# Will this change to a Trainium2 kernel pass its check?

The kernel runs 3 model parts in a row (retnet, t5enc, opt) on the 8 cores of one Trainium2 chip. It is written with Tile and Bass and kept as a source tree under src/, which a build step joins into one file. The check builds it, runs it in the instruction-level simulator with the race detector on, and compares the outputs with a reference. The source before the change passes.

## The change

~~~diff
--- a/src/common/arena.py
+++ b/src/common/arena.py
@@ -7,7 +7,7 @@
     ("recv1", 12288),
     ("send", 15360),
     ("resid", 6144),
-    ("norm", 16448),
+    ("norm", 17984),
     ("act", 30720),
     ("att", 21504),
     ("const", 6144),
--- a/src/common/boundary.py
+++ b/src/common/boundary.py
@@ -24,6 +24,8 @@
     def send(self, g, tile):
         self.counts[g] = self.env.exchange.scatter(self.recv[g], tile.rearrange("p s i t -> p s (i t)"), self.slots[g])
         self.sent[g] = self.env.loom.clock
+        if g == self.groups - 1:
+            self.env.stream.hold()
     def rows(self, g):
         return slice(g * self.per, (g + 1) * self.per)
     def add_to(self, x, bias, after):
--- a/src/common/gather.py
+++ b/src/common/gather.py
@@ -5,6 +5,5 @@
     out, slot = flat.rearrange("p (r f) -> p r f", r=CORES), env.exchange.slot()
     count = env.exchange.gather(out, mine.rearrange("p k t -> p (k t)"), slot)
     env.exchange.arrived(slot, count, out)
-    env.stream.yield_to(env.hidden[chunk.home])
     return Gathered(flat.rearrange("p (r k t) -> p r k t", r=CORES, k=KT), chunk)
 
--- a/src/common/outputs.py
+++ b/src/common/outputs.py
@@ -1,6 +1,7 @@
 from src.common.kinds import BF16, CORES, KT, MODEL, P
-ROUNDED, ROWS = 10816, 12352
-LANDING_US = 10.0
+ROWS = 13888
+LANDING_US = 12.0
+PITCH = MODEL + 64
 def emit(env, index, chunk, y, bank):
     nc, own = env.nc, chunk.own
     rows = env.arena.sbuf("norm", [own, MODEL], BF16, ROWS)
@@ -15,10 +16,10 @@
     return env.loom.spawn(ship(env, index, chunk, rows))
 def ship(env, index, chunk, rows):
     landing, slot = env.landing[index][chunk.index], env.exchange.slot()
-    place = landing.rearrange("(j r t) f -> r j t f", r=CORES, j=chunk.tiles)
+    place = landing[:, :MODEL].rearrange("(j r t) f -> r j t f", r=CORES, j=chunk.tiles)
     count = env.exchange.to_root([(lambda rank: place[rank], rows, slot)])
     yield LANDING_US
     with env.tc.If(env.pid == 0):
         env.exchange.arrived(slot, count, landing)
-        env.nc.gpsimd.dma_start(out=env.outs[index][chunk.cols, :], in_=landing)
+        env.nc.gpsimd.dma_start(out=env.outs[index][chunk.cols, :], in_=landing[:, :MODEL])
 
--- a/src/common/residual.py
+++ b/src/common/residual.py
@@ -1,9 +1,9 @@
 from src.common.kinds import BF16, F32, KT, P
-from src.common.outputs import ROUNDED
+ROUNDED = 10816
 def streams(env, chunks):
     return [env.arena.sbuf("resid", [P, KT, c.own], F32, c.index * 3072) for c in chunks]
 def rounded(env, chunk, x):
-    y = env.arena.sbuf("norm", [P, KT, chunk.own], BF16, ROUNDED)
+    y = env.arena.sbuf("norm", [P, KT, chunk.own], BF16, ROUNDED + 1536 * chunk.index)
     env.nc.vector.tensor_copy(y, x)
     return y
 
--- a/src/common/settle.py
+++ b/src/common/settle.py
@@ -1,5 +1,4 @@
 from src.common.gather import gather
-from src.common.outputs import emit
 from src.common.residual import rounded
 class Turn:
     def __init__(self):
@@ -15,9 +14,11 @@
     norm = make_norm(x)
     yield from boundary.add_to(x, bias, norm.group)
     mine = yield from norm.finish()
+    hidden = gather(env, boundary.chunk, mine)
+    env.stream.release(env.hidden[boundary.chunk.home])
     env.turn.leave()
-    return gather(env, boundary.chunk, mine)
-def to_layer(env, boundary, x, bias, index, make_norms, bank):
+    return hidden
+def to_layer(env, boundary, x, bias, make_norms):
     yield from env.turn.take()
     yield from boundary.add_to(x, bias, None)
     y, hidden = rounded(env, boundary.chunk, x), []
@@ -25,7 +26,7 @@
         norm = make_norm()
         norm.group(slice(0, 16))
         hidden.append(gather(env, chunk, (yield from norm.finish())))
-    yield from emit(env, index, boundary.chunk, y, bank)
+    env.stream.release(env.hidden[boundary.chunk.home] if hidden else None)
     env.turn.leave()
-    return hidden
+    return y, hidden
 
--- a/src/common/stream.py
+++ b/src/common/stream.py
@@ -1,7 +1,7 @@
 from src.common.arena import REGIONS
 from src.common.kinds import BF16, P
 RING_BYTES = dict(REGIONS)["ring"]
-LANES = 10
+LANES = 3
 DONE = 16
 class Load:
     def __init__(self, src, cols):
@@ -27,7 +27,7 @@
 class Stream:
     def __init__(self, env, loads):
         self.env, self.waiting, self.live, self.head, self.count = env, list(loads), [], 0, 0
-        self.behind = None
+        self.held, self.behind = 0, None
         self.lanes = [env.tc.alloc_semaphore(f"weights{i}") for i in range(LANES)]
     def room(self, need):
         if not self.live:
@@ -39,7 +39,7 @@
             return 0 if need <= tail else None
         return self.head if self.head + need <= tail else None
     def pump(self, most=None):
-        while self.waiting and most != 0 and (at := self.room(self.waiting[0].nbytes)) is not None:
+        while self.waiting and not self.held and most != 0 and (at := self.room(self.waiting[0].nbytes)) is not None:
             most = None if most is None else most - 1
             load = self.waiting.pop(0)
             load.at, self.head = at, at + load.nbytes
@@ -56,8 +56,11 @@
                 nc.sync.keepalive_nop([nc.sync.lower_ap(self.behind)])
             nc.sync.dma_start(out=load.tile, in_=load.view()).then_inc(lane, DONE)
         self.behind = None
-    def yield_to(self, tile):
-        self.behind = tile
+    def hold(self):
+        self.held += 1
+    def release(self, tile):
+        self.held, self.behind = self.held - 1, tile
+        self.pump()
     def free(self, load):
         load.freed = True
         while self.live and self.live[0].freed:
--- a/src/opt/layer.py
+++ b/src/opt/layer.py
@@ -43,5 +43,5 @@
         x, bias = self.x[c.index], self.vec("b_down")
         if self.layer + 1 < LAYERS:
             return to_hidden(self.env, self.second[c.index], x, bias, lambda x: self.norm(c, self.layer + 1, "a"))
-        return to_layer(self.env, self.second[c.index], x, bias, 2, lambda y: [], OUT_BANK)
+        return to_layer(self.env, self.second[c.index], x, bias, lambda y: [])
 
--- a/src/retnet/layer.py
+++ b/src/retnet/layer.py
@@ -58,5 +58,5 @@
         def norms(y):
             env.nc.vector.tensor_copy(x, y)
             return [(c, lambda: Rms(env, x, c.own, self.gain("t5enc_g_a"), None, EPS, NORM_BANK))]
-        return to_layer(env, self.second[c.index], x, None, 0, norms, OUT_BANK)
+        return to_layer(env, self.second[c.index], x, None, norms)
 
--- a/src/schedule.py
+++ b/src/schedule.py
@@ -4,8 +4,9 @@
 from src.common.consts import Consts
 from src.common.env import Env
 from src.common.exchange import Exchange
-from src.common.kinds import BF16, CORES, ENGINES, KT, MODEL, P
+from src.common.kinds import BF16, CORES, ENGINES, KT, P
 from src.common.loom import Loom
+from src.common.outputs import PITCH, emit
 from src.common.settle import Turn
 from src.common.stream import Stream
 from src.common.tokens import LONG, SHORT
@@ -23,7 +24,7 @@
         flat = lambda name: arena.sbuf(name, [P, CORES * KT * 48], BF16)
         env.hidden, env.recv = [flat(f"hidden{c}") for c in range(2)], [flat(f"recv{c}") for c in range(2)]
         chunks = (LONG, LONG, SHORT)
-        env.landing = [[env.nc.dram_tensor(f"rows{i}_{c.index}", [c.width, MODEL], BF16)[:, :] for c in chunks[i]] for i in range(3)]
+        env.landing = [[env.nc.dram_tensor(f"rows{i}_{c.index}", [c.width, PITCH], BF16)[:, :] for c in chunks[i]] for i in range(3)]
         receives = [*env.hidden, *env.recv, *(t for pair in env.landing for t in pair)]
         env.exchange = stack.enter_context(Exchange(tc, receives, slots=80))
         stack.enter_context(tc.manual_schedule(engines=ENGINES))
@@ -77,12 +78,16 @@
     a, b = LONG
     t5 = T5enc(env, weights[0], x)
     side = Banks(env.arena, (6, 7))
-    hid = loom.join(done_a)[0]
+    y = [None, None]
+    y[0], (hid,) = loom.join(done_a)
     for part in "kvq":
         loom.run(t5.project(a, hid, part, env.banks))
-    hid = loom.join(done_b)[0]
+    y[1], (hid,) = loom.join(done_b)
+    t5.load_bias()
     for part in "kv":
         loom.run(t5.project(b, hid, part, env.banks))
+    for c in LONG:
+        loom.spawn(emit(env, 0, c, y[c.index], 7))
     loom.braid((t5.attend(a), 20), (t5.project(b, hid, "q", side), 6.3))
     attend = t5.attend(b)
     out = t5.project_out(a, side)
@@ -94,12 +99,16 @@
     to_b = loom.spawn(t5.settle(b))
     loom.run(t5.gated(a, loom.join(to_a), env.banks), t5.down(a, env.banks))
     done_a = loom.spawn(t5.finish(a))
-    loom.run(t5.gated(b, loom.join(to_b), env.banks))
-    opt_layers(env, weights[1:], t5, done_a)
-def opt_layers(env, weights, t5, done):
+    gated = t5.gated(b, loom.join(to_b), env.banks)
+    loom.some(gated, 4)
+    y, hidden = loom.join(done_a)
+    loom.some(gated, 2)
+    loom.spawn(emit(env, 1, a, y, 7))
+    loom.run(gated)
+    opt_layers(env, weights[1:], t5, hidden)
+def opt_layers(env, weights, t5, hidden):
     loom = env.loom
     a, b = SHORT
-    hidden = loom.join(done)
     bufs = opt_plan.Buffers(env)
     filler = t5.down(LONG[1], env.banks)
     first, second = (Opt(env, i, weights[i], t5.opt_x, bufs) for i in range(2))
@@ -112,13 +121,15 @@
     loom.run(first.project_out(b))
     to_b = loom.spawn(first.settle(b))
     loom.run(filler)
-    loom.spawn(t5.finish(LONG[1]))
+    last = loom.spawn(t5.finish(LONG[1]))
     hidden = mlp(loom, first, (to_a, to_b))
+    loom.spawn(emit(env, 1, LONG[1], loom.join(last)[0], 3))
     tasks = []
     for c in SHORT:
         loom.run(all_parts(second, c, loom.join(hidden[c.index])), second.attend(c), second.project_out(c))
         tasks.append(loom.spawn(second.settle(c)))
-    mlp(loom, second, tasks)
+    for c, task in zip(SHORT, mlp(loom, second, tasks)):
+        loom.spawn(emit(env, 2, c, loom.join(task)[0], 3))
     while loom.tasks:
         loom.join(loom.tasks[0])
 def all_parts(opt, c, hidden):
--- a/src/t5enc/bias.py
+++ b/src/t5enc/bias.py
@@ -7,7 +7,7 @@
     for h in range(HEADS):
         row = src[h : h + 1, :]
         windows = bass.AP(tensor=row.tensor, offset=row.offset, ap=[[1, P], [1, BIAS_COLS]])
-        env.nc.scalar.dma_start(out=bufs.bias[:, h, :], in_=windows)
+        env.nc.sync.dma_start(out=bufs.bias[:, h, :], in_=windows)
 def window(bufs, h, query_tile, first, width):
     at = 640 - query_tile * P + first
     return bufs.bias[:, h, at : at + width]
--- a/src/t5enc/layer.py
+++ b/src/t5enc/layer.py
@@ -16,8 +16,9 @@
         self.env, self.w, self.x, self.bufs = env, weights, x, Buffers(env)
         self.evac, self.opt_x = Evac(env.nc), [None, None]
         self.first, self.second = [None, None], [None, None]
-        bias.load(env, self.bufs)
         self.soft = attend.softmax(env, self.bufs)
+    def load_bias(self):
+        bias.load(self.env, self.bufs)
     def project(self, c, hidden, part, banks):
         last, h = c is CHUNKS[-1], self.bufs.heads
         if part == "q":
@@ -41,7 +42,7 @@
         acts = [self.bufs.hid[c.index][:, e, :] for e in range(HIDDEN // P)]
         return partial_sums(self.env, self.w.down, acts, b, banks, self.evac, c is CHUNKS[-1])
     def finish(self, c):
-        return to_layer(self.env, self.second[c.index], self.x[c.index], None, 1, self.opt_norms if c.index == 0 else lambda y: [], OUT_BANK)
+        return to_layer(self.env, self.second[c.index], self.x[c.index], None, self.opt_norms if c.index == 0 else lambda y: [])
     def opt_norms(self, y):
         env, out = self.env, []
         for s in SHORT:
~~~

## Review

No result has been printed yet. The change touches the arena, the weight stream, the outputs and the schedule. The second part of src/schedule.py holds the schedule from the t5enc part on. Which tasks and banks are in use there when the moved emits would run?

~~~text
$ cat -n src/schedule.py | sed -n '72,135p'
72	    loom.run(ret.up(b, loom.join(to_b)), ret.down(b))
73	    done_b = loom.spawn(ret.finish(b))
74	    t5enc_then_opt(env, weights[1:], ret.x, done_a, done_b)
75	def t5enc_then_opt(env, weights, x, done_a, done_b):
76	    loom = env.loom
77	    a, b = LONG
78	    t5 = T5enc(env, weights[0], x)
79	    side = Banks(env.arena, (6, 7))
80	    hid = loom.join(done_a)[0]
81	    for part in "kvq":
82	        loom.run(t5.project(a, hid, part, env.banks))
83	    hid = loom.join(done_b)[0]
84	    for part in "kv":
85	        loom.run(t5.project(b, hid, part, env.banks))
86	    loom.braid((t5.attend(a), 20), (t5.project(b, hid, "q", side), 6.3))
87	    attend = t5.attend(b)
88	    out = t5.project_out(a, side)
89	    for _ in range(8):
90	        loom.some(out, 2)
91	        loom.some(attend, 1)
92	    to_a = loom.spawn(t5.settle(a))
93	    loom.run(out, attend, t5.project_out(b, side))
94	    to_b = loom.spawn(t5.settle(b))
95	    loom.run(t5.gated(a, loom.join(to_a), env.banks), t5.down(a, env.banks))
96	    done_a = loom.spawn(t5.finish(a))
97	    loom.run(t5.gated(b, loom.join(to_b), env.banks))
98	    opt_layers(env, weights[1:], t5, done_a)
99	def opt_layers(env, weights, t5, done):
100	    loom = env.loom
101	    a, b = SHORT
102	    hidden = loom.join(done)
103	    bufs = opt_plan.Buffers(env)
104	    filler = t5.down(LONG[1], env.banks)
105	    first, second = (Opt(env, i, weights[i], t5.opt_x, bufs) for i in range(2))
106	    for part in "kvq":
107	        loom.run(first.project(a, hidden[0], part))
108	    loom.braid((first.attend(a), 8), (all_parts(first, b, hidden[1]), 6.3))
109	    loom.run(first.project_out(a))
110	    to_a = loom.spawn(first.settle(a))
111	    loom.braid((first.attend(b), 4), (take(filler, 5), 5))
112	    loom.run(first.project_out(b))
113	    to_b = loom.spawn(first.settle(b))
114	    loom.run(filler)
115	    loom.spawn(t5.finish(LONG[1]))
116	    hidden = mlp(loom, first, (to_a, to_b))
117	    tasks = []
118	    for c in SHORT:
119	        loom.run(all_parts(second, c, loom.join(hidden[c.index])), second.attend(c), second.project_out(c))
120	        tasks.append(loom.spawn(second.settle(c)))
121	    mlp(loom, second, tasks)
122	    while loom.tasks:
123	        loom.join(loom.tasks[0])
124	def all_parts(opt, c, hidden):
125	    for part in "kvq":
126	        yield from opt.project(c, hidden, part)
127	def take(stage, steps):
128	    for _ in range(steps):
129	        yield next(stage)
130	def mlp(loom, opt, tasks):
131	    out = []
132	    for c in SHORT:
133	        loom.run(opt.up(c, loom.join(tasks[c.index])), opt.down(c))
134	        out.append(loom.spawn(opt.finish(c)))
135	    return out
~~~

src/schedule.py imports src/common/loom.py. How does the loom run spawned tasks, and what do join, some and the clock do with a task that is waiting?

~~~text
$ cat -n src/common/loom.py | sed -n '1,46p'
1	PE_COLS_PER_US = 1950.0
2	def pe_us(matmuls, cols):
3	    return matmuls * max(cols, 60) / PE_COLS_PER_US
4	class Task:
5	    def __init__(self, gen, due):
6	        self.gen, self.due, self.done, self.value = gen, due, False, None
7	    def resume(self, clock):
8	        try:
9	            self.due = clock + next(self.gen)
10	        except StopIteration as end:
11	            self.done, self.value = True, end.value
12	class Loom:
13	    def __init__(self):
14	        self.clock, self.tasks = 0.0, []
15	    def spawn(self, gen):
16	        task = Task(gen, self.clock)
17	        self.tasks.append(task)
18	        return task
19	    def step(self, us):
20	        self.clock += us
21	        for task in self.tasks:
22	            while not task.done and task.due <= self.clock:
23	                task.resume(self.clock)
24	        self.tasks = [t for t in self.tasks if not t.done]
25	    def run(self, *stages):
26	        for stage in stages:
27	            for us in stage:
28	                self.step(us)
29	    def some(self, stage, steps):
30	        for _ in range(steps):
31	            self.step(next(stage))
32	    def braid(self, *shares):
33	        live = [[0.0, total, stage] for stage, total in shares]
34	        while live:
35	            one = min(live, key=lambda x: x[0] / x[1])
36	            try:
37	                us = next(one[2])
38	            except StopIteration:
39	                live.remove(one)
40	                continue
41	            one[0] += us
42	            self.step(us)
43	    def join(self, task):
44	        while not task.done:
45	            self.step(max(0.05, min(t.due for t in self.tasks) - self.clock))
46	        return task.value
~~~

The change also grows a region in src/common/arena.py. Which offsets and regions are declared there, and what total does growing norm by 1536 bytes give?

~~~text
$ cat -n src/common/arena.py | sed -n '1,53p'
1	from src.common.kinds import P, size_of
2	REGIONS = (
3	    ("ring", 65536),
4	    ("hidden0", 12288),
5	    ("hidden1", 12288),
6	    ("recv0", 12288),
7	    ("recv1", 12288),
8	    ("send", 15360),
9	    ("resid", 6144),
10	    ("norm", 16448),
11	    ("act", 30720),
12	    ("att", 21504),
13	    ("const", 6144),
14	)
15	BANK = 2048
16	class Arena:
17	    def __init__(self, sbuf, psum):
18	        self.pools, self.at, self.count = (sbuf, psum), {}, 0
19	        base = 0
20	        for name, size in REGIONS:
21	            self.at[name] = (base, size)
22	            base += size
23	        self.total = base
24	    def sbuf(self, region, shape, dtype, at=0):
25	        base, size = self.at[region]
26	        need = size_of(dtype)
27	        for n in shape[1:]:
28	            need *= n
29	        assert at + need <= size, (region, shape, at, need, size)
30	        return self._tile(self.pools[0], shape, dtype, base + at)
31	    def bank(self, index, shape, dtype):
32	        return self._tile(self.pools[1], shape, dtype, index * BANK)
33	    def _tile(self, pool, shape, dtype, offset):
34	        assert shape[0] <= P
35	        self.count += 1
36	        name = f"t{self.count}"
37	        return pool.tile(list(shape), dtype, name=name, tag=name, bufs=1, offset=offset)
38	class Carve:
39	    def __init__(self, arena, region, at=0):
40	        self.arena, self.region, self.at = arena, region, at
41	    def tile(self, shape, dtype):
42	        t = self.arena.sbuf(self.region, shape, dtype, self.at)
43	        need = size_of(dtype)
44	        for n in shape[1:]:
45	            need *= n
46	        self.at += -(-need // 32) * 32
47	        return t
48	class Banks:
49	    def __init__(self, arena, indices):
50	        self.arena, self.indices, self.turn = arena, indices, 0
51	    def take(self, shape, dtype):
52	        self.turn += 1
53	        return self.arena.bank(self.indices[(self.turn - 1) % len(self.indices)], shape, dtype)
~~~

The change moves rows to offset 13888 in src/common/outputs.py. What does emit do on which engine and bank, and when does it read the rounded tile?

~~~text
$ cat -n src/common/outputs.py | sed -n '1,23p'
1	from src.common.kinds import BF16, CORES, KT, MODEL, P
2	ROUNDED, ROWS = 10816, 12352
3	LANDING_US = 10.0
4	def emit(env, index, chunk, y, bank):
5	    nc, own = env.nc, chunk.own
6	    rows = env.arena.sbuf("norm", [own, MODEL], BF16, ROWS)
7	    half = KT // 2
8	    for h in range(2):
9	        turned = env.arena.bank(bank, [own, half, P], BF16)
10	        for k in range(half):
11	            nc.tensor.transpose(turned[:, k, :], y[:, h * half + k, :], env.const.identity)
12	        cols = slice(h * half * P, (h + 1) * half * P)
13	        nc.vector.tensor_copy(rows[:, cols], turned.rearrange("t k p -> t (k p)"))
14	        yield 1.5
15	    return env.loom.spawn(ship(env, index, chunk, rows))
16	def ship(env, index, chunk, rows):
17	    landing, slot = env.landing[index][chunk.index], env.exchange.slot()
18	    place = landing.rearrange("(j r t) f -> r j t f", r=CORES, j=chunk.tiles)
19	    count = env.exchange.to_root([(lambda rank: place[rank], rows, slot)])
20	    yield LANDING_US
21	    with env.tc.If(env.pid == 0):
22	        env.exchange.arrived(slot, count, landing)
23	        env.nc.gpsimd.dma_start(out=env.outs[index][chunk.cols, :], in_=landing)
~~~

The change takes emit out of to_layer in src/common/settle.py. Where in the old to_layer and the old to_hidden do the turn, the rounding and the gathers stand?

~~~text
$ cat -n src/common/settle.py | sed -n '1,30p'
1	from src.common.gather import gather
2	from src.common.outputs import emit
3	from src.common.residual import rounded
4	class Turn:
5	    def __init__(self):
6	        self.taken = False
7	    def take(self):
8	        while self.taken:
9	            yield 0.2
10	        self.taken = True
11	    def leave(self):
12	        self.taken = False
13	def to_hidden(env, boundary, x, bias, make_norm):
14	    yield from env.turn.take()
15	    norm = make_norm(x)
16	    yield from boundary.add_to(x, bias, norm.group)
17	    mine = yield from norm.finish()
18	    env.turn.leave()
19	    return gather(env, boundary.chunk, mine)
20	def to_layer(env, boundary, x, bias, index, make_norms, bank):
21	    yield from env.turn.take()
22	    yield from boundary.add_to(x, bias, None)
23	    y, hidden = rounded(env, boundary.chunk, x), []
24	    for chunk, make_norm in make_norms(y):
25	        norm = make_norm()
26	        norm.group(slice(0, 16))
27	        hidden.append(gather(env, chunk, (yield from norm.finish())))
28	    yield from emit(env, index, boundary.chunk, y, bank)
29	    env.turn.leave()
30	    return hidden
~~~

src/common/outputs.py lines 6 to 14 take rows before a yield between the halves. The changed schedule spawns two emits together, so their rows could interleave. Other hazards are bank 7 shared with side, three lanes, the held stream, the arena total and the landing pitch. src/common/arena.py line 37 calls pool.tile with an explicit offset and bufs=1. Which files and lines of the docs say how tiles at the same offset are released and ordered?

~~~text
$ grep -rnE 'offset=|overlap|released|release\b' docs
(library or docs, not printed)
~~~

The grep pointed to docs/trainium-docs/programming-models/02-tile.md lines 48 to 65 on tiles with offsets. What must the first write of an overlapping tile wait for, and what happens if the earlier tile is used again later?

~~~text
$ cat -n docs/trainium-docs/programming-models/02-tile.md | sed -n '38,100p'
(library or docs, not printed)
~~~

The 02-tile.md page says that the first write of a tile waits for the last use of earlier tiles on its bytes. Rows of the two emits share offset 13888. src/schedule.py line 29 passes ENGINES to manual_schedule, which decides whether the vector queue keeps program order. Which engines does src/common/kinds.py put in that list?

~~~text
$ cat -n src/common/kinds.py | sed -n '1,13p'
1	from concourse import mybir
2	BF16, F32, I32 = mybir.dt.bfloat16, mybir.dt.float32, mybir.dt.int32
3	ACT = mybir.ActivationFunctionType
4	ALU = mybir.AluOpType
5	AXIS_X, AXIS_XY = mybir.AxisListType.X, mybir.AxisListType.XY
6	ENGINE = mybir.EngineType
7	ENGINES = {ENGINE.PE, ENGINE.Activation, ENGINE.DVE, ENGINE.Pool, ENGINE.SP}
8	P = 128
9	CORES = 8
10	MODEL = 2048
11	KT = MODEL // P
12	def size_of(dtype):
13	    return mybir.dt.size(dtype)
~~~

src/schedule.py line 29 opens tc.manual_schedule and the page 02-tile.md leaves the order on an engine unsaid in the lines read. Which lines of the docs describe manual_schedule?

~~~text
$ grep -rnE manual_schedule docs
(library or docs, not printed)
~~~

src/common/kinds.py line 7 lists PE, Activation, DVE, Pool and SP. The grep pointed to 02-tile.md lines 184 to 194 on manual_schedule. What does that page say when a wait in the written order points to a later instruction of the same engine?

~~~text
$ cat -n docs/trainium-docs/programming-models/02-tile.md | sed -n '182,215p'
(library or docs, not printed)
~~~

The arena sizes at src/common/arena.py lines 3 to 13 sum to 211008, and the change adds 1536 for 212544 bytes. Which lines of the docs state the usable SBUF bytes per partition on this chip?

~~~text
$ grep -rnE '(SBUF|sbuf|artition).*(20[0-9]|19[0-9]) ?K|K(i)?B.*per partition|212[,]?[0-9]{3}|bytes per partition.*SBUF' docs
(library or docs, not printed)
~~~

01-sbuf.md line 22 gives about 208 KiB, 212992 bytes, above 212544. On the rows: does every caller in src/ of env.turn and of emit show that something still serialises emits?

~~~text
$ grep -rnE 'turn\.take\(|turn\.leave\(|emit\(|ship\(' src
src/common/outputs.py:4:def emit(env, index, chunk, y, bank):
src/common/outputs.py:15:    return env.loom.spawn(ship(env, index, chunk, rows))
src/common/outputs.py:16:def ship(env, index, chunk, rows):
src/common/settle.py:14:    yield from env.turn.take()
src/common/settle.py:18:    env.turn.leave()
src/common/settle.py:21:    yield from env.turn.take()
src/common/settle.py:28:    yield from emit(env, index, boundary.chunk, y, bank)
src/common/settle.py:29:    env.turn.leave()
~~~

The list over src/ shows turn.take only at src/common/settle.py lines 14 and 21, and the old emit at line 28 inside the turn. The diff puts emit outside it and gives emit no take. Still open are the three lanes, bank 7 and the ring while held.

## Verdict

1. The change moves emit out of to_layer. Before, emit ran between turn.take and turn.leave (src/common/settle.py lines 21 to 29), so its rows were written whole before another emit began.
2. Now the schedule spawns emit for both LONG chunks with no step between. Loom.step (src/common/loom.py lines 19 to 24) resumes each due emit up to one yield, since emit yields 1.5 (src/common/outputs.py line 14). Written order: first half of chunk a, first half of chunk b, second half of a, second half of b (src/common/outputs.py lines 8 to 14).
3. Each emit takes its own rows tile at the same norm offset, 13888. By 02-tile.md line 48, the first write of b's rows waits for the last use of a's rows. That use comes after a's second vector copy and in ship.
4. DVE is in ENGINES (src/common/kinds.py line 7), so it keeps written order. The second copy of a stands behind the first copy of b, which waits for it: a cycle. Line 206 of that page names the refusal.
5. Closed: the arena, 211008 + 1536 = 212544 bytes, under about 208 KiB (01-sbuf.md line 22). The y tiles end at 12352 and 13888, so y and rows are apart.
6. Open, weighed as less likely: three lanes with loads in flight, loads missing while held, bank 7 order, landing pitch. The cycle is the heaviest risk: deadlock at build.

Forecast: deadlock.

## The check

~~~text
tile_stack_retnet_t5enc_opt.py: 43 modules, 1400 lines
E   concourse.bass_interp.DeadlockException: Deadlock detected!
E   Tile t427_3151 (needed by I-8996, InstRemoteWaitInc from src/common/stream.py:54) is waiting for a slot of tag 't427' (without tag= or offset=, a tile's tag is its name) of pool 'arena' (bufs=1); live tiles on the bytes of that tag's free slots: t207_1334.
E   Tile t372_2370 (needed by I-2371, InstMatmult from src/common/heads.py:58) is waiting for a slot of tag 't372' (without tag= or offset=, a tile's tag is its name) of pool 'banks' (bufs=1); live tiles on the bytes of that tag's free slots: t371_2360.
E   Tile t370_2359 (needed by I-2369, InstTensorCopy from src/common/outputs.py:14) is waiting for a slot of tag 't370' (without tag= or offset=, a tile's tag is its name) of pool 'arena' (bufs=1); live tiles on the bytes of that tag's free slots: t368_2348.
E   If tiles on the same bytes must be live at the same time, give one of them other bytes, for example with offset= or a larger ring window.
Core 0 deadlocked waiting for tile slot t427_3151 (space=SB, bytes=524288, tag=Some("t427_arena_95")) in I-8996
Core 0 deadlocked waiting for tile slot t372_2370 (space=PSUM, bytes=262144, tag=Some("t372_banks_98")) in I-2371
Core 0 deadlocked waiting for tile slot t370_2359 (space=SB, bytes=524288, tag=Some("t370_arena_95")) in I-2369
(cores stuck: [0]; every core's waits and its program are in check.log)
1 failed
~~~

## Finding the cause

The output shows the copy at src/common/outputs.py line 14 waiting to place t370_2359 in the arena while t368_2348 is live, which matches the rows cycle of the verdict. A turn for emits needs a field on env. Does src/common/env.py accept a new attribute?

~~~text
$ cat -n src/common/env.py | sed -n '1,4p'
1	class Env:
2	    def __init__(self, tc, ins, outs, arena):
3	        self.tc, self.nc, self.ins, self.outs, self.arena = tc, tc.nc, ins, outs, arena
4	        self.loom = self.const = self.vectors = self.stream = self.exchange = self.turn = None
~~~

The check names t368, t370, t371 and t372 in its message, and check.log may hold the chain of waits among them. Which lines of check.log name these tiles or the instructions I-2369 and I-2371?

~~~text
$ grep -rnE 't368_|t370_|t371_|I-2369|I-2371' check.log
2:Core 0, ins I-2372, InstMatmult from src/common/heads.py:58 deadlocked waiting for instruction I-2371, InstMatmult from src/common/heads.py:58 to start in instruction I-2372
4:Core 0, ins I-2373, InstActivation from src/common/heads.py:59 deadlocked waiting for instruction I-2371, InstMatmult from src/common/heads.py:58 to complete in instruction I-2373
6:Core 0, ins I-2375, InstMatmult from src/common/heads.py:58 deadlocked waiting for instruction I-2371, InstMatmult from src/common/heads.py:58 to start in instruction I-2375
49:Core 0, ins I-2387, InstTensorCopy from src/common/outputs.py:14 deadlocked waiting for instruction I-2369, InstTensorCopy from src/common/outputs.py:14 to start in instruction I-2387
109:Core 0, ins I-2669, BassTileSwitchBlock from src/common/exchange.py:24 deadlocked waiting for instruction I-2369, InstTensorCopy from src/common/outputs.py:14 to complete in instruction I-2669
6435:Core 0, ins I-4509, InstTensorCopy from src/common/outputs.py:14 deadlocked waiting for instruction I-2369, InstTensorCopy from src/common/outputs.py:14 to start in instruction I-4509
6547:Core 0, ins I-4548, InstTensorCopy from src/common/outputs.py:14 deadlocked waiting for instruction I-2369, InstTensorCopy from src/common/outputs.py:14 to start in instruction I-4548
24829:Core 0, ins I-8856, BassTilePoolBoundary (release boundary of pool banks) from src/schedule.py:21 deadlocked waiting for instruction I-2371, InstMatmult from src/common/heads.py:58 to complete in instruction I-8856
26154:Core 0, ins I-8856, BassTilePoolBoundary (release boundary of pool banks) from src/schedule.py:21 deadlocked waiting for instruction I-2369, InstTensorCopy from src/common/outputs.py:14 to complete in instruction I-8856
29087:Core 0, ins I-8857, BassTilePoolBoundary (release boundary of pool arena) from src/schedule.py:21 deadlocked waiting for instruction I-2369, InstTensorCopy from src/common/outputs.py:14 to complete in instruction I-8857
30843:Core 0, ins I-8857, BassTilePoolBoundary (release boundary of pool arena) from src/schedule.py:21 deadlocked waiting for instruction I-2371, InstMatmult from src/common/heads.py:58 to complete in instruction I-8857
33902:Core 0, ins I-9205, BassTileRelease from test_sim_stack_retnet_t5enc_opt.py::865 deadlocked waiting for instruction I-2371, InstMatmult from src/common/heads.py:58 to complete in instruction I-9205
35054:Core 0, ins I-9534, BassTileRelease from test_sim_stack_retnet_t5enc_opt.py::865 deadlocked waiting for instruction I-2371, InstMatmult from src/common/heads.py:58 to complete in instruction I-9534
35744:Core 0, ins I-9570, BassTileRelease from test_sim_stack_retnet_t5enc_opt.py::865 deadlocked waiting for instruction I-2369, InstTensorCopy from src/common/outputs.py:14 to complete in instruction I-9570
[cut]
~~~

The patch has to change the changed emit and ship, since the check now runs on them. How do the lines of src/common/outputs.py read after the change?

~~~text
$ cat -n src/common/outputs.py | sed -n '1,25p'
1	from src.common.kinds import BF16, CORES, KT, MODEL, P
2	ROWS = 13888
3	LANDING_US = 12.0
4	PITCH = MODEL + 64
5	def emit(env, index, chunk, y, bank):
6	    nc, own = env.nc, chunk.own
7	    rows = env.arena.sbuf("norm", [own, MODEL], BF16, ROWS)
8	    half = KT // 2
9	    for h in range(2):
10	        turned = env.arena.bank(bank, [own, half, P], BF16)
11	        for k in range(half):
12	            nc.tensor.transpose(turned[:, k, :], y[:, h * half + k, :], env.const.identity)
13	        cols = slice(h * half * P, (h + 1) * half * P)
14	        nc.vector.tensor_copy(rows[:, cols], turned.rearrange("t k p -> t (k p)"))
15	        yield 1.5
16	    return env.loom.spawn(ship(env, index, chunk, rows))
17	def ship(env, index, chunk, rows):
18	    landing, slot = env.landing[index][chunk.index], env.exchange.slot()
19	    place = landing[:, :MODEL].rearrange("(j r t) f -> r j t f", r=CORES, j=chunk.tiles)
20	    count = env.exchange.to_root([(lambda rank: place[rank], rows, slot)])
21	    yield LANDING_US
22	    with env.tc.If(env.pid == 0):
23	        env.exchange.arrived(slot, count, landing)
24	        env.nc.gpsimd.dma_start(out=env.outs[index][chunk.cols, :], in_=landing[:, :MODEL])
~~~

The spawns of emit in src/schedule.py are new in the change. At which lines do the emits and the Turn stand there now?

~~~text
$ grep -rnE 'emit\(|Turn|env\.turn' src
src/schedule.py:10:from src.common.settle import Turn
src/schedule.py:31:        env.loom, env.turn, env.sends = Loom(), Turn(), SendRing(arena)
src/schedule.py:90:        loom.spawn(emit(env, 0, c, y[c.index], 7))
src/schedule.py:106:    loom.spawn(emit(env, 1, a, y, 7))
src/schedule.py:126:    loom.spawn(emit(env, 1, LONG[1], loom.join(last)[0], 3))
src/schedule.py:132:        loom.spawn(emit(env, 2, c, loom.join(task)[0], 3))
src/common/outputs.py:5:def emit(env, index, chunk, y, bank):
src/common/settle.py:3:class Turn:
src/common/settle.py:13:    yield from env.turn.take()
src/common/settle.py:19:    env.turn.leave()
src/common/settle.py:22:    yield from env.turn.take()
src/common/settle.py:30:    env.turn.leave()
~~~

src/common/env.py lines 2 to 4 set plain attributes, so env accepts another one. check.log line 49 ties the later copy I-2387 to I-2369, the outputs.py line 14 copy. Does a turn of their own for the emits, kept until the send, remove this cycle?

The message names t370_2359, the rows tile of the second emit, waiting at src/common/outputs.py line 14 (I-2369) for t368_2348, the rows tile of the first, on the same bytes at offset 13888. src/schedule.py line 90 spawns both emits with no step between. The loom runs each to its yield at outputs.py line 15, so the first-half copy of the second emit precedes the second-half copy of the first, I-2387, on DVE. I-2369 needs t368 released. The sends of t368 need I-2387, and I-2387 has to wait for I-2369 to start (check.log line 49). The change set this off by moving emit out of the turn that to_layer held. The bank wait of t372_2370 for t371_2360 likely follows, since I-2369 reads t371.

~~~diff
--- a/src/common/outputs.py
+++ b/src/common/outputs.py
@@ -4,6 +4,7 @@
 PITCH = MODEL + 64
 def emit(env, index, chunk, y, bank):
     nc, own = env.nc, chunk.own
+    yield from env.emitting.take()
     rows = env.arena.sbuf("norm", [own, MODEL], BF16, ROWS)
     half = KT // 2
     for h in range(2):
@@ -18,6 +19,7 @@
     landing, slot = env.landing[index][chunk.index], env.exchange.slot()
     place = landing[:, :MODEL].rearrange("(j r t) f -> r j t f", r=CORES, j=chunk.tiles)
     count = env.exchange.to_root([(lambda rank: place[rank], rows, slot)])
+    env.emitting.leave()
     yield LANDING_US
     with env.tc.If(env.pid == 0):
         env.exchange.arrived(slot, count, landing)
--- a/src/schedule.py
+++ b/src/schedule.py
@@ -28,7 +28,7 @@
         receives = [*env.hidden, *env.recv, *(t for pair in env.landing for t in pair)]
         env.exchange = stack.enter_context(Exchange(tc, receives, slots=80))
         stack.enter_context(tc.manual_schedule(engines=ENGINES))
-        env.loom, env.turn, env.sends = Loom(), Turn(), SendRing(arena)
+        env.loom, env.turn, env.emitting, env.sends = Loom(), Turn(), Turn(), SendRing(arena)
         env.banks = Banks(arena, (0, 1, 2, 3))
         program(env)
 def program(env):
~~~

The build should order the second emit after the send of the first, so the cycle over rows disappears and the kernel likely passes. The lanes reduced to three and the held stream were not closed and remain the likeliest source of another failure.

~~~text
tile_stack_retnet_t5enc_opt.py: 43 modules, 1402 lines
Relative error of output 0 in the simulator: 5.062e-03
Relative error of output 1 in the simulator: 6.643e-03
Relative error of output 2 in the simulator: 8.049e-03
1 passed
~~~

The fix was run again with one part left out at a time (lines of the changed kernel):
- src/common/outputs.py:7: needed; without it: E   concourse.bass_interp.DeadlockException: Deadlock detected!
- src/common/outputs.py:21: needed; without it: 
- src/schedule.py:31: needed; without it: E   AttributeError: 'common_env__Env' object has no attribute 'emitting'

## Why

The changed kernel failed at the build with "Deadlock detected!". src/schedule.py line 90 spawned the emits of both LONG chunks with no step between, and the loom ran each to its yield at src/common/outputs.py line 15. Both rows tiles lie at offset 13888 of norm. The first-half copy of the second emit, I-2369, waited for t368_2348, the first emit's rows. The first emit ships these only after its second-half copy, I-2387, which waited for I-2369 to start. With a second Turn, taken before rows is placed and left after the call of to_root, the kernel passed; without the take at line 7 the deadlock returned. In these runs, emits that interleaved their writes to rows on the same bytes failed, while the source before the change and the patched version, which finished one emit's writes before the next emit's began, passed.

Read before the verdict: src/schedule.py:72-135, src/common/loom.py:1-46, src/common/arena.py:1-53, src/common/outputs.py:1-23, src/common/settle.py:1-30, docs/trainium-docs/programming-models/02-tile.md:38-100, src/common/kinds.py:1-13, docs/trainium-docs/programming-models/02-tile.md:182-215.
